# Will this change to a Trainium2 kernel pass its check?

The kernel runs 4 model parts in a row (aimv2, gmlpb, mamba370, rnnt) on the 8 cores of one Trainium2 chip. It is written with Tile and Bass and kept as a source tree under src/, which a build step joins into one file. The check builds it, runs it in the instruction-level simulator with the race detector on, and compares the outputs with a reference. The source before the change passes.

## The change

~~~diff
--- a/src/common/stream.py
+++ b/src/common/stream.py
@@ -1,17 +1,24 @@
 from src.common.arena import RING, SLOT, SLOTS
 from src.common.lanes import Lane
 from src.common.section import finished
+PIECE, WINDOW = 256 * 1024, 3
+def pieces(out, src):
+    if len(out.shape) != 3 or out.shape[0] != 128:
+        return [(out, src)]
+    n = out.shape[1]
+    step = max(1, PIECE // (2 * 128 * out.shape[2]))
+    return [(out[:, i:min(i + step, n), :], src[:, i:min(i + step, n), :]) for i in range(0, n, step)]
 class Stream:
     def __init__(self, k, loads, slots):
         self.k, self.loads, self.next = k, loads, 0
         self.lane = [Lane(k.tc, f"slot{s}") for s in range(SLOTS + 1)]
         self.slot = {load[0]: s for load, s in zip(loads, slots, strict=True)}
         self.holder, self.freed = {}, set()
-        self.credit, self.arrival = {}, {}
+        self.credit, self.arrival, self.going = {}, {}, []
         k.lanes += self.lane
         k.loose |= set(self.lane)
     def restart(self):
-        self.credit, self.arrival = {}, {}
+        self.credit, self.arrival, self.going = {}, {}, []
     def take(self, engine):
         name, shape, _ = self.loads[self.next]
         s = self.slot[name]
@@ -27,8 +34,12 @@
         while upto not in self.holder.values() or self.holder[self.slot[upto]] != upto:
             name, _, parts = self.loads[self.next]
             t, lane = self.take(k.nc.sync), self.lane[self.slot[name]]
-            for where, src in parts(k):
-                lane.dma(k.nc.sync.dma_start(out=t[where], in_=src))
+            for where, whole in parts(k):
+                for out, src in pieces(t[where], whole):
+                    if len(self.going) >= WINDOW:
+                        before, count = self.going[-WINDOW]
+                        before.hold(k.nc.sync, count)
+                    self.going.append((lane, lane.dma(k.nc.sync.dma_start(out=out, in_=src))))
             self.arrival[name] = lane.n
             finished(k, name, (lane, lane.n))
     def ready(self, engine, *names):
--- a/src/schedule.py
+++ b/src/schedule.py
@@ -11,14 +11,14 @@
 from src.rnnt.last import last
 from src.rnnt import loads as rnnt_loads
 LOADS = [*gmlpb_loads.POSITION, *aimv2_loads.FIRST, *mamba_loads.W_IN, *aimv2_loads.DOWN[0],
-         *gmlpb_loads.W_IN, gmlpb_loads.W_OUT[0], aimv2_loads.DOWN[1][0], gmlpb_loads.W_OUT[1], aimv2_loads.DOWN[1][1], mamba_loads.W_OUT[2], aimv2_loads.DOWN[1][2],
+         *gmlpb_loads.W_IN, gmlpb_loads.W_OUT[0], aimv2_loads.DOWN[1][0], gmlpb_loads.W_OUT[1], mamba_loads.W_OUT[2], *aimv2_loads.DOWN[1][1:],
          *mamba_loads.W_OUT[:2], *rnnt_loads.GATES[2:], *rnnt_loads.GATES[:2], *rnnt_loads.DENSE]
 SLOT = [*range(14), 1,
         0, 2, 3,
         4, 5, 6,
         7, 0, 2, 14,
-        8, 10, 9,
-        0, 11, 13, 12,
+        8, 10,
+        0, 9, 11, 13, 12,
         2, 7, 1, 14,
         10, 3, 13, 12, 0]
 def run(k):
~~~

## Review

The diff changes the loop that issues loads in src/common/stream.py to split loads and hold the sync engine, and reorders LOADS and SLOT in src/schedule.py. This read opens the whole of src/common/stream.py: how do take, ready and the freeing of slots order a slot's reuse?

~~~text
$ cat -n src/common/stream.py | sed -n '1,75p'
1	from src.common.arena import RING, SLOT, SLOTS
2	from src.common.lanes import Lane
3	from src.common.section import finished
4	class Stream:
5	    def __init__(self, k, loads, slots):
6	        self.k, self.loads, self.next = k, loads, 0
7	        self.lane = [Lane(k.tc, f"slot{s}") for s in range(SLOTS + 1)]
8	        self.slot = {load[0]: s for load, s in zip(loads, slots, strict=True)}
9	        self.holder, self.freed = {}, set()
10	        self.credit, self.arrival = {}, {}
11	        k.lanes += self.lane
12	        k.loose |= set(self.lane)
13	    def restart(self):
14	        self.credit, self.arrival = {}, {}
15	    def take(self, engine):
16	        name, shape, _ = self.loads[self.next]
17	        s = self.slot[name]
18	        old = self.holder.get(s)
19	        assert old is None or old in self.freed, f"{name} would overwrite {old}, which is still in use"
20	        for lane, count in self.credit.pop(s, ()):
21	            lane.hold(engine, count)
22	        self.holder[s] = name
23	        self.next += 1
24	        return self.k.place(name, RING + SLOT * s, shape)
25	    def issue(self, upto):
26	        k = self.k
27	        while upto not in self.holder.values() or self.holder[self.slot[upto]] != upto:
28	            name, _, parts = self.loads[self.next]
29	            t, lane = self.take(k.nc.sync), self.lane[self.slot[name]]
30	            for where, src in parts(k):
31	                lane.dma(k.nc.sync.dma_start(out=t[where], in_=src))
32	            self.arrival[name] = lane.n
33	            finished(k, name, (lane, lane.n))
34	    def ready(self, engine, *names):
35	        for name in names:
36	            if name in self.arrival:
37	                self.lane[self.slot[name]].hold(engine, self.arrival[name])
38	    def release(self, name, lane, count, last=True, also=()):
39	        s = self.slot[name]
40	        arrived = [(self.lane[s], self.arrival[name])] if name in self.arrival else []
41	        finished(self.k, name, *arrived, (lane, count), *also)
42	        if last:
43	            self.credit[s] = ((lane, count), *also)
44	            self.freed.add(name)
~~~

Stream.take asserts that the slot's old holder is freed and holds the engine passed to it on the slot's credits (issue passes sync); restart drops the credits and arrivals. Stream uses Lane from src/common/lanes.py and the change keeps lane.dma's return value and calls before.hold. What does Lane.dma return, what does hold wait on, and do several DMAs in flight on one lane share one count?

~~~text
$ cat -n src/common/lanes.py | sed -n '1,70p'
1	class Lane:
2	    def __init__(self, tc, name):
3	        self.sem, self.n, self.seen = tc.alloc_semaphore(name), 0, {}
4	    def restart(self):
5	        self.n, self.seen = 0, {}
6	    def __call__(self, inst, by=1):
7	        inst.then_inc(self.sem, by)
8	        self.n += by
9	        return self.n
10	    def dma(self, inst):
11	        return self(inst, 16)
12	    def hold(self, engine, count=None):
13	        count = self.n if count is None else count
14	        if count > self.seen.get(engine.engine, 0):
15	            engine.wait_ge(self.sem, count)
16	            self.seen[engine.engine] = count
17	class Ring:
18	    def __init__(self, items):
19	        self.items, self.turn = list(items), -1
20	        self.credit = [None] * len(self.items)
21	    def take(self, *engines):
22	        self.turn += 1
23	        credit = self.credit[self.turn % len(self.items)]
24	        for lane, count in credit or ():
25	            for engine in engines:
26	                lane.hold(engine, count)
27	        return self.items[self.turn % len(self.items)]
28	    def give(self, *credit):
29	        self.credit[self.turn % len(self.items)] = credit
30	class Steps:
31	    def __init__(self, k):
32	        self.k, self.at, self.reader = k, {}, {}
33	    def need(self, engine, *names):
34	        for name in names:
35	            lane, count = self.at[name]
36	            lane.hold(engine, count)
37	    def mark(self, name, lane, inst):
38	        self.at[name] = (lane, lane(inst))
39	    def take(self, engine, buffer, reader):
40	        if buffer in self.reader:
41	            self.need(engine, self.reader[buffer])
42	        self.reader[buffer] = reader
~~~

Lane.dma adds 16 and returns the running count; hold emits wait_ge on the lane's one semaphore, so pieces of one slot share a count (src/common/lanes.py:7-16). The hazards are a partial count met by a later piece, a moved load waiting on a late release, and two tensors in a slot. This read opens src/schedule.py from the diff: in which order are loads issued?

~~~text
$ cat -n src/schedule.py | sed -n '1,80p'
1	from src.aimv2 import loads as aimv2_loads
2	from src.aimv2.attention import attention
3	from src.aimv2.dense import dense
4	from src.common import exchange, outputs
5	from src.gmlpb import loads as gmlpb_loads
6	from src.gmlpb.config import RUN
7	from src.gmlpb.dense_out import dense_out
8	from src.gmlpb.spatial import spatial
9	from src.mamba370 import loads as mamba_loads
10	from src.mamba370.sequence import sequence
11	from src.rnnt.last import last
12	from src.rnnt import loads as rnnt_loads
13	LOADS = [*gmlpb_loads.POSITION, *aimv2_loads.FIRST, *mamba_loads.W_IN, *aimv2_loads.DOWN[0],
14	         *gmlpb_loads.W_IN, gmlpb_loads.W_OUT[0], aimv2_loads.DOWN[1][0], gmlpb_loads.W_OUT[1], aimv2_loads.DOWN[1][1], mamba_loads.W_OUT[2], aimv2_loads.DOWN[1][2],
15	         *mamba_loads.W_OUT[:2], *rnnt_loads.GATES[2:], *rnnt_loads.GATES[:2], *rnnt_loads.DENSE]
16	SLOT = [*range(14), 1,
17	        0, 2, 3,
18	        4, 5, 6,
19	        7, 0, 2, 14,
20	        8, 10, 9,
21	        0, 11, 13, 12,
22	        2, 7, 1, 14,
23	        10, 3, 13, 12, 0]
24	def run(k):
25	    attention(k)
26	    turn = "R e S t -> S e R t"
27	    exchange.send(k, (k["recv1a"][:], k["send1a"][:], turn), (k["recv1b"][:], k["send1b"][:], turn))
28	    dense(k)
29	    exchange.send(k, (k["recv2"][:], k["gvn"][:].rearrange("p (s f) -> p s f", s=8), f"R (t q) S f -> S (R t) q f;t={RUN}"))
30	    spatial(k)
31	    exchange.send(k, *[(k[f"recv3_{q}"][:], k[f"send3_{q}"][:], "R f S t -> S f R t") for q in range(2)])
32	    dense_out(k)
33	    exchange.send(k, (k["recv4"][:], k["send4"][:], "R p q l -> S p R q l"))
34	    arrived = k.nc.gpsimd.tensor_copy(k["ghalf"][0:1, 0:1], k["recv4"][0:1, 0, 0, 0:1])
35	    early = outputs.gather_early(k, arrived)
36	    sequence(k)
37	    exchange.send(k, *[(k[f"recv5_{f}"][:], k[f"send5_{f}"][:], "R p S l -> S p R l") for f in range(2)])
38	    arrived = k.nc.gpsimd.tensor_copy(k["ghalf"][0:1, 1:2], k["recv5_1"][0:1, 0, 0:1])
39	    with k.tc.issue_after(arrived.ins):
40	        exchange.send(k, *[(k[f"recvb_{i}"][:], k[f"sendb_{i}"][:], "R p S q l -> S p R q l") for i in range(2)])
41	    outputs.store_early(k, *early)
42	    last(k)
43	    outputs.late(k, arrived)
~~~

The diff reorders loads and splits their transfers. Which lines in src/ call issue, release, ready or restart, and which read stream.holder, freed or arrival?

~~~text
$ grep -rnE '\.(issue|release|restart|ready)\(|\.(holder|freed|arrival)\b' src
src/aimv2/down.py:10:        k.stream.ready(nc.tensor, f"down{n}{f // 8}")
src/aimv2/down.py:32:            k.stream.ready(nc.tensor, f"down{n}{f // 8}")
src/aimv2/down.py:41:            k.stream.release(f"down{n}{j}", k.pe, k.pe.n)
src/aimv2/project.py:12:            k.stream.ready(nc.tensor, f"wo{h // 4}")
src/aimv2/project.py:28:                k.stream.release(f"wo{j}", k.pe, c)
src/aimv2/dense.py:21:            k.stream.release(f"wp{h}", *sums.at[f"WS{4 * h + 3}"])
src/aimv2/dense.py:23:        k.stream.issue("wzv")
src/aimv2/dense.py:30:        k.stream.issue("wpg")
src/aimv2/dense.py:42:                k.stream.issue(ISSUE[g])
src/aimv2/dense.py:82:        k.stream.issue("wout1")
src/aimv2/attention.py:60:        k.stream.issue("wo0")
src/aimv2/attention.py:62:        k.stream.issue("up2")
src/aimv2/attention.py:104:        k.stream.issue("gate3")
src/aimv2/gate_up.py:20:            k.stream.ready(k.nc.tensor, name)
src/aimv2/gate_up.py:28:                k.stream.release(f"{m}{f // 4}", k.pe, k.pe.n)
src/aimv2/gate_up.py:30:                k.stream.release("gu5", k.pe, k.pe.n)
src/common/section.py:5:        lane.restart()
src/common/section.py:6:    k.stream.restart()
src/common/stream.py:9:        self.holder, self.freed = {}, set()
src/common/stream.py:10:        self.credit, self.arrival = {}, {}
src/common/stream.py:14:        self.credit, self.arrival = {}, {}
src/common/stream.py:18:        old = self.holder.get(s)
src/common/stream.py:19:        assert old is None or old in self.freed, f"{name} would overwrite {old}, which is still in use"
src/common/stream.py:22:        self.holder[s] = name
src/common/stream.py:27:        while upto not in self.holder.values() or self.holder[self.slot[upto]] != upto:
src/common/stream.py:32:            self.arrival[name] = lane.n
src/common/stream.py:36:            if name in self.arrival:
src/common/stream.py:37:                self.lane[self.slot[name]].hold(engine, self.arrival[name])
src/common/stream.py:40:        arrived = [(self.lane[s], self.arrival[name])] if name in self.arrival else []
src/common/stream.py:44:            self.freed.add(name)
src/gmlpb/dense_in.py:31:        k.stream.ready(nc.tensor, name)
src/gmlpb/dense_in.py:53:            k.stream.ready(nc.tensor, *[name for name, *_ in pieces])
src/gmlpb/dense_in.py:61:        k.stream.release(f"win{j}", pe, pe.n)
src/gmlpb/dense_out.py:15:        k.stream.ready(nc.tensor, "wout0", "wout1")
src/gmlpb/dense_out.py:29:            k.stream.release(f"wout{h}", pe, c)
src/gmlpb/offset.py:6:    k.stream.ready(nc.scalar, name)
src/gmlpb/position.py:7:        k.stream.ready(g, name)
src/mamba370/partial.py:13:        k.stream.ready(g, "mwos")
src/mamba370/sequence.py:22:        k.stream.issue("rin0")
src/mamba370/sequence.py:74:        k.stream.release("wf", k.pe, k.pe.n)
(56 lines in all)
~~~

The order shown is attention, dense, spatial, dense_out, sequence, last (src/schedule.py:24-43); src/aimv2/dense.py:23-82 issues up to named loads, which release their slots at src/aimv2/down.py:41 and elsewhere; section.py:5-6 restarts. This read takes lines 1-80 of src/aimv2/dense.py: which issue reaches the moved loads?

~~~text
$ cat -n src/aimv2/dense.py | sed -n '1,80p'
1	from src.aimv2 import gate_up
2	from src.aimv2.down import first_out, first_sums
3	from src.aimv2.project import Own
4	from src.common import vectors
5	from src.common.dims import ACT, GELU, LN_EXP, SILU
6	from src.common.lanes import Steps
7	from src.common.section import behind as ending, finished, section
8	from src.gmlpb import dense_in, offset
9	from src.gmlpb.loads import constants
10	from src.mamba370 import weights
11	EARLY = 4
12	ISSUE = {1: "down01", 2: "win1", 4: "win2", 5: "down10"}
13	def dense(k):
14	    nc = k.nc
15	    with section(k, "aimv2_dense"):
16	        own = Own(k)
17	        sums = Steps(k)
18	        for h in (1, 0):
19	            for c in range(4):
20	                offset.row_sum(k, sums, 4 * h + c)
21	            k.stream.release(f"wp{h}", *sums.at[f"WS{4 * h + 3}"])
22	        diagonal = offset.diagonal(k, sums)
23	        k.stream.issue("wzv")
24	        rows = constants(k, k.io[0])
25	        own.last_sums()
26	        own.sums(0)
27	        own.last_root()
28	        c = own.sums(1)
29	        k.pe.hold(nc.sync, c)
30	        k.stream.issue("wpg")
31	        ready = [own.last_turn(k.bank[6])]
32	        own.root()
33	        for lane, c in ready:
34	            lane.hold(nc.tensor, c)
35	        gate_up.ahead(k, 0, (k.bank[0], k.bank[1]))
36	        ready += own.turn((k.bank[7], k.bank[6]))
37	        gate_up.ahead(k, 1, (k.bank[2], k.bank[3]))
38	        k.stream.take(nc.vector)
39	        nc.scalar.preload_act_table_set(SILU)
40	        def behind(g):
41	            if g in ISSUE:
42	                k.stream.issue(ISSUE[g])
43	            if g == 1:
44	                weights.halves(k)
45	            if 2 <= g <= 4:
46	                weights.fold(k, g - 2)
47	        ready = gate_up.gate_up(k, ready, behind)
48	        nc.scalar.preload_act_table_set(LN_EXP)
49	        k.act(nc.scalar.activation(k["hf"][:], k["spread"][:, vectors.A_LOG], ACT.Exp))
50	        k.dve.hold(nc.tensor, ready[-2])
51	        weights.tap_diagonals(k)
52	        pieces = [(k.bank[6], slice(0, 384)), (k.bank[4], slice(384, 512))]
53	        counts = [first_sums(k, 0, bank, cols=cols, late=(gate_up.GROUPS[-1][0], ready[-1])) for bank, cols in pieces]
54	        k.io[0].hold(nc.tensor, rows)
55	        k.io[0].hold(nc.vector, rows)
56	        seconds = [k.bank[b] for b in (5, 7, 0)]
57	        dense_in.open_second(k, seconds)
58	        places = [k.bank[b] for b in (1, 2, 3, 6)]
59	        k.pool.hold(nc.tensor, diagonal)
60	        counts += [offset.product(k, i, places[i]) for i in range(3)]
61	        ready = dense_in.norm_in(k, [(lambda i=i, p=p: first_out(k, 0, *p, counts[i]), p[1]) for i, p in enumerate(pieces)], k.bank[4])
62	        nc.scalar.preload_act_table_set(GELU)
63	        k.dve.hold(nc.tensor, ready - 4)
64	        counts.append(offset.product(k, 3, places[3]))
65	        engines = ((nc.scalar, k.act), (nc.vector, k.dve))
66	        added = [offset.product_out(k, i, places[i], counts[2 + i], *engines[i % 2]) for i in range(4)]
67	        finished(k, "goff", *added[2:])
68	        done = dense_in.second_half(k, ready, seconds)
69	        nc.scalar.preload_act_table_set(LN_EXP)
70	        c = dense_in.norm_second(k, done)
71	        ready = dense_in.rstd_second(k, c)
72	        send = dense_in.scale_second(k, ready)
73	        finished(k, "gvn", (k.dve, send))
74	        nc.scalar.preload_act_table_set(GELU)
75	        banks = [k.bank[b] for b in (3, 1, 2)]
76	        for lane, c in added:
77	            lane.hold(nc.tensor, c)
78	        counts = dense_in.first_half(k, banks)
79	        pairs = (k.bank[6], k.bank[4]), seconds[0:2]
80	        sums = gate_up.later(k, 0, pairs[0])
~~~

src/aimv2/dense.py:42 issues to down10 at group 5 and line 82 issues to wout1; the loads that changed places, mamba W_OUT[2] and DOWN[1][1], stand after wout1 and come with a later issue. src/schedule.py takes wout0 and wout1 from src/gmlpb/loads.py. This read opens that file: which shapes and parts do its loads have, so how many pieces does each split into?

~~~text
$ cat -n src/gmlpb/loads.py | sed -n '1,40p'
1	from src.common.dims import A, AB, ABC, rows_a
2	from src.gmlpb.config import DIM, HALF, OURS, T
3	ALL = slice(None)
4	def _w_in(j):
5	    return lambda k: [(ALL, k.ins["gmlpb_w_in0"][:, 1024 * j:1024 * j + 1024].rearrange("(k p) n -> p k n", p=128))]
6	def _w_pos(h):
7	    def parts(k):
8	        w = k.ins["gmlpb_w_pos0"]
9	        out = [((slice(0, A), c), rows_a(w, T)[4 * h + c]) for c in range(4)]
10	        for lo, n in ((A, 4), (AB, 32)):
11	            rows = w[480:512, :] if n == 4 else w[512:768, :]
12	            out.append((slice(lo, lo + n), rows.rearrange("(c r) s -> r c s", c=8)[:, 4 * h:4 * h + 4]))
13	        return out
14	    return parts
15	def _w_out(h):
16	    def parts(k):
17	        w = k.ins["gmlpb_w_out0"]
18	        whole, pairs = w.rearrange("(c f) n -> f c n", f=OURS)[0:128], w.rearrange("(j h f) n -> h f j n", h=2, f=OURS)[:, 128:192]
19	        if h == 0:
20	            return [(ALL, whole[:, 0:6])]
21	        return [((ALL, slice(0, 2)), whole[:, 6:8]), *[((slice(64 * i, 64 * i + 64), slice(2, 6)), pairs[i]) for i in range(2)]]
22	    return parts
23	POSITION = [(f"wp{h}", [ABC, 4, T], _w_pos(h)) for h in range(2)]
24	W_IN = [(f"win{j}", [128, 4, 1024], _w_in(j)) for j in (1, 2, 0)]
25	W_OUT = [(f"wout{h}", [128, 6, DIM], _w_out(h)) for h in range(2)]
26	def constants(k, lane):
27	    ins, row, start = k.ins, k["brow"], k.nc.sync.dma_start
28	    lane.dma(start(out=row[32:33, :], in_=ins["gmlpb_b_in0"].unsqueeze(0)[:, HALF:2 * HALF]))
29	    lane.dma(start(out=row[96:97, 0:512], in_=ins["gmlpb_b_out0"].unsqueeze(0)))
30	    return lane.n
~~~

src/gmlpb/loads.py:5,24 gives win tensors of 128 x 4 x 1024 from one transfer, so pieces makes 4 transfers on one lane, and the fourth hold waits for the first's count with the second and third in flight. What do the docs say about a wait on a partial count of several DMAs on one semaphore?

~~~text
$ grep -rnE '([Ss]emaphore.*(race|DMA|dma|queue|partial))|(DMA.*(out of order|in order|complete|completion))' docs
(library or docs, not printed)
~~~

The docs answer: engines/05-dma-engines.md:152 says that with two DMAs in flight on one semaphore, a wait for a partial multiple of 16 can pass before the earlier one landed. Does the simulator's race detector report such a wait, and in which words? The search covers lib/concourse for semaphore races and for waits that several increments can meet.

~~~text
$ grep -rnE '([Ss]emaphore|sem).*(race|racy|ambiguous|in flight|unordered)|[Ss]emaphore race' lib/concourse
(library or docs, not printed)
~~~

The result named no report of a partial count; lib/concourse/bass_interp.py:4482 speaks of programs without races. Which lines of lib/concourse define the race detector itself?

~~~text
$ grep -rnE '[Rr]ace.?[Dd]etect|detect_race|RaceKind|SemRace|semaphore_race|races_found|sem_wait_race' lib/concourse
(library or docs, not printed)
~~~

The search pointed to lib/concourse/race_detector.pyi, class RaceDetector at line 112, and to bass.py:1412, where detection is on by default. This read takes the stub from line 1: does it say that a wait met by increments not ordered with one another is an error?

~~~text
$ cat -n lib/concourse/race_detector.pyi | sed -n '1,75p'
(library or docs, not printed)
~~~

The stub does not state the rule, though race_detector.pyi:42 declares SemaphoreRace as a kind of race. Open beside the partial count is the moved mamba W_OUT[2]: src/schedule.py puts it before DOWN[1][1:]. src/aimv2/down.py:10-41 readies and releases the down tensors. Which waits and releases there free a slot?

~~~text
$ cat -n src/aimv2/down.py | sed -n '1,60p'
1	from src.common.dims import ABC, ALU, D
2	from src.common.pe import Feed
3	from src.common.section import finished
4	TILES = 22
5	def first_pieces(k, n, bank, lo=0, hi=TILES, cols=slice(0, 512), late=(TILES, 0)):
6	    nc = k.nc
7	    for f in range(lo, hi):
8	        if f == late[0]:
9	            k.dve.hold(nc.tensor, late[1])
10	        k.stream.ready(nc.tensor, f"down{n}{f // 8}")
11	        last = nc.tensor.matmul(bank[0:ABC, cols], k["hid"][:, f, 0:ABC], k[f"down{n}{f // 8}"][:, f % 8, cols], start=f == lo, stop=f == hi - 1)
12	        if f == hi - 1:
13	            k.pe(last)
14	        yield
15	def first_sums(k, *args, **kwargs):
16	    Feed(first_pieces(k, *args, **kwargs)).drain()
17	    return k.pe.n
18	def first_part(k, bank, count):
19	    k.pe.hold(k.nc.vector, count)
20	    finished(k, ["x1_0", "x1p"], (k.dve, k.dve(k.nc.vector.tensor_tensor(k["x1p"][:], bank[0:ABC, :], k["x1_0"][:, 512:1024], ALU.add))))
21	def first_out(k, n, bank, cols=slice(0, 512), count=None):
22	    k.pe.hold(k.nc.vector, count)
23	    place = slice(512 * n + cols.start, 512 * n + cols.stop)
24	    x = k["x1p"][:, cols] if n else k["x1_0"][:, place]
25	    c = k.dve(k.nc.vector.tensor_tensor(k["y0_0"][:, place], bank[0:ABC, cols], x, ALU.add))
26	    finished(k, "y0_0", (k.dve, c))
27	    return c
28	def rest_sums(k, bank, lo, hi):
29	    nc = k.nc
30	    for f in range(lo, hi):
31	        for n in range(2):
32	            k.stream.ready(nc.tensor, f"down{n}{f // 8}")
33	            last = nc.tensor.matmul(bank[D * n:D * n + D, :], k["hid"][:, f, ABC:ABC + D], k[f"down{n}{f // 8}"][:, f % 8, :], start=f == lo, stop=f == hi - 1)
34	        if f == hi - 1:
35	            k.pe(last)
36	        if f % 2:
37	            yield
38	def release(k, *pieces):
39	    for j in pieces:
40	        for n in range(2):
41	            k.stream.release(f"down{n}{j}", k.pe, k.pe.n)
42	def rest_out(k, bank, count, name):
43	    k.pe.hold(k.nc.vector, count)
44	    finished(k, name, (k.dve, k.dve(k.nc.vector.tensor_tensor(k[name][:], bank[:], k["x1_1"][:], ALU.add))))
~~~

src/common/section.py:5-6 restarts each lane and the stream, and Stream adds its lanes to k.loose, so the going list and its counts must be dropped at the same place. What does a section restart reset, and what becomes of a loose lane?

~~~text
$ cat -n src/common/section.py | sed -n '1,60p'
1	from contextlib import contextmanager
2	@contextmanager
3	def section(k, name):
4	    for lane in k.lanes:
5	        lane.restart()
6	    k.stream.restart()
7	    k.used, k.early, done = {}, {}, {}
8	    with k.tc.tile_critical(name=name, done=done):
9	        yield
10	        ends = [(lane, lane.n) for lane in k.lanes if lane.n and lane not in k.loose]
11	        for tensor_name, tensor in k.used.items():
12	            for lane, count in k.early.get(tensor_name, ends):
13	                done.setdefault((lane.sem, count), []).append(tensor[:])
14	        for lane in k.lanes:
15	            if lane.n:
16	                done.setdefault((lane.sem, lane.n), [])
17	    k.used = None
18	def finished(k, names, *at):
19	    last = {}
20	    for lane, count in at:
21	        last[lane] = max(count, last.get(lane, 0))
22	    at = tuple(last.items())
23	    for n in [names] if isinstance(names, str) else names:
24	        k.early[n] = at
25	def behind(k):
26	    t = k["scrap"]
27	    k.dve(k.nc.vector.memset(t[0:1, 0:1], 0.0))
28	    k.act(k.nc.scalar.copy(t[32:33, 0:1], k["eps"][32:33, :]))
29	    if k.pool.n:
30	        k.pool.hold(k.nc.gpsimd)
31	        k.pool(k.nc.gpsimd.memset(t[64:65, 0:1], 0.0))
~~~

The last lines answer the restart question in part: section.py:4-16 resets lane counts and lists the final count of each lane with a count in done; what becomes of the semaphore values was not shown. down.py:38-41 releases both halves of a down piece on k.pe; slot 0 and slot 9 stay open. The partial count on one lane weighs most. Does the check report it?

## Verdict

1. The change splits three-dimensional, 128-partition loads into pieces, makes sync wait before a piece for the piece three earlier, and moves mamba W_OUT[2] before DOWN[1][1:].
2. Before, Stream.issue put no wait on sync between transfers except the credits in take (stream.py:20-21), and ready waited for the load's final count (stream.py:32, 37).
3. Now gmlpb/loads.py:5 and 24 give each win load 128 x 4 x 1024 in one part. step is 262144 // (2 * 128 * 1024) = 1, so it becomes four pieces on one slot lane. Each adds 16 to that lane's one semaphore (lanes.py:7-11).
4. Before piece four, sync waits for piece one's count, base + 16 (lanes.py:15). Pieces two and three are already issued on the same semaphore, with no wait for either. Their increments can meet it; engines/05-dma-engines.md:152 states that such a wait can pass early. This likely fires; race_detector.pyi:42 has a SemaphoreRace class, though its rule was not seen.
5. Readers still wait for the final count, so data arrival stays guarded.
6. Restart: going is emptied with the lane counts (section.py:4-6), so no stale count is held.
7. Open: the moved load may wait on a late release of its slot, and its slot sharing was not worked through; take asserts the old holder is freed (stream.py:19). Both weigh less.

Forecast: semaphore race.

## The check

~~~text
tile_stack_aimv2_gmlpb_mamba370_rnnt.py: 51 modules, 2280 lines
E   concourse.bass_interp.WorkerRaceCondition: Worker process crashed during simulation: 1 (exit code 1), 2 (exit code 1), 3 (exit code 1), 4 (exit code 1), 5 (exit code 1), 6 (exit code 1), 7 (exit code 1), 8 (exit code 1)
E   Worker 1 raised bass_rust.SemaphoreRace: SP (I-139) waits for semaphore $121 slot0 >= 16, which can be met by SP (I-135) (incremented it to 16) and also by SP (I-137) (incremented it to 48): on hardware the wait may pass after either.
E   (The other workers' errors are in this exception's `raised`, and on stderr.)
1 failed
~~~

## Finding the cause

The check answered yes: wait I-139 for slot0 >= 16 can be met by I-135 and by I-137, the partial count named in the trace. A cure could give pieces lanes of their own, taken in turn. Which lines in src/ read a stream's lanes, arrival or credit, or use loose or slot lanes, and so would have to follow?

~~~text
$ grep -rnE 'stream\.(lane|take|arrival|credit|slot|going|holder)|loose|Stream\(|k\.lanes|\.lanes\b|alloc_semaphore' src
src/main.py:25:    k.stream = Stream(k, schedule.LOADS, schedule.SLOT)
src/aimv2/dense.py:6:from src.common.lanes import Steps
src/aimv2/dense.py:38:        k.stream.take(nc.vector)
src/aimv2/attention.py:8:from src.common.lanes import Steps
src/aimv2/gate_up.py:2:from src.common.lanes import Ring
src/common/section.py:4:    for lane in k.lanes:
src/common/section.py:10:        ends = [(lane, lane.n) for lane in k.lanes if lane.n and lane not in k.loose]
src/common/section.py:14:        for lane in k.lanes:
src/common/kit.py:3:from src.common.lanes import Lane
src/common/kit.py:24:        self.lanes = [*self.engine_lanes, *self.io]
src/common/kit.py:25:        self.loose = set(self.io)
src/common/stream.py:2:from src.common.lanes import Lane
src/common/stream.py:18:        k.lanes += self.lane
src/common/stream.py:19:        k.loose |= set(self.lane)
src/common/lanes.py:3:        self.sem, self.n, self.seen = tc.alloc_semaphore(name), 0, {}
src/mamba370/sequence.py:3:from src.common.lanes import Steps
~~~

The question of the moved load stays open: whether mamba W_OUT[2] in its new place waits on a late release. Which lines in src/ name issue calls, the loads mwo and the down tensors, and the release calls after src/aimv2/dense.py:82?

~~~text
$ grep -rnE 'stream\.(issue|release)|release\(k|mwo|W_OUT|DOWN|down\{' src
src/aimv2/down.py:10:        k.stream.ready(nc.tensor, f"down{n}{f // 8}")
src/aimv2/down.py:11:        last = nc.tensor.matmul(bank[0:ABC, cols], k["hid"][:, f, 0:ABC], k[f"down{n}{f // 8}"][:, f % 8, cols], start=f == lo, stop=f == hi - 1)
src/aimv2/down.py:32:            k.stream.ready(nc.tensor, f"down{n}{f // 8}")
src/aimv2/down.py:33:            last = nc.tensor.matmul(bank[D * n:D * n + D, :], k["hid"][:, f, ABC:ABC + D], k[f"down{n}{f // 8}"][:, f % 8, :], start=f == lo, stop=f == hi - 1)
src/aimv2/down.py:38:def release(k, *pieces):
src/aimv2/down.py:41:            k.stream.release(f"down{n}{j}", k.pe, k.pe.n)
src/aimv2/project.py:28:                k.stream.release(f"wo{j}", k.pe, c)
src/aimv2/dense.py:21:            k.stream.release(f"wp{h}", *sums.at[f"WS{4 * h + 3}"])
src/aimv2/dense.py:23:        k.stream.issue("wzv")
src/aimv2/dense.py:30:        k.stream.issue("wpg")
src/aimv2/dense.py:42:                k.stream.issue(ISSUE[g])
src/aimv2/dense.py:82:        k.stream.issue("wout1")
src/aimv2/attention.py:60:        k.stream.issue("wo0")
src/aimv2/attention.py:62:        k.stream.issue("up2")
src/aimv2/attention.py:104:        k.stream.issue("gate3")
src/aimv2/loads.py:14:DOWN = [[(f"down{n}{j}", [128, 8, 512], _down(n, j, cnt)) for j, cnt in enumerate((8, 8, 6))] for n in range(2)]
src/aimv2/gate_up.py:28:                k.stream.release(f"{m}{f // 4}", k.pe, k.pe.n)
src/aimv2/gate_up.py:30:                k.stream.release("gu5", k.pe, k.pe.n)
src/schedule.py:13:LOADS = [*gmlpb_loads.POSITION, *aimv2_loads.FIRST, *mamba_loads.W_IN, *aimv2_loads.DOWN[0],
src/schedule.py:14:         *gmlpb_loads.W_IN, gmlpb_loads.W_OUT[0], aimv2_loads.DOWN[1][0], gmlpb_loads.W_OUT[1], mamba_loads.W_OUT[2], *aimv2_loads.DOWN[1][1:],
src/schedule.py:15:         *mamba_loads.W_OUT[:2], *rnnt_loads.GATES[2:], *rnnt_loads.GATES[:2], *rnnt_loads.DENSE]
src/gmlpb/dense_in.py:61:        k.stream.release(f"win{j}", pe, pe.n)
src/gmlpb/dense_out.py:29:            k.stream.release(f"wout{h}", pe, c)
src/gmlpb/loads.py:25:W_OUT = [(f"wout{h}", [128, 6, DIM], _w_out(h)) for h in range(2)]
src/mamba370/partial.py:13:        k.stream.ready(g, "mwos")
src/mamba370/partial.py:15:            last = g.tensor_scalar(k["mwos"][:, f], k["mwos"][:, f], column(k, "own_g_o", 2)[:, f:f + 1], None, ALU.mult)
src/mamba370/partial.py:22:        last = nc.tensor.matmul(k.bank[number][:], k["mwos"][:, f, 128 * t:128 * t + 128], k[f"send5_{f}"][:].rearrange("p c l -> p (c l)"), start=f == 0, stop=f == 1)
src/mamba370/sequence.py:22:        k.stream.issue("rin0")
src/mamba370/sequence.py:74:        k.stream.release("wf", k.pe, k.pe.n)
src/mamba370/sequence.py:111:        k.stream.issue("rin1")
src/mamba370/sequence.py:126:        k.stream.release("mwos", *s.at["Y3"])
src/mamba370/own.py:37:    k.stream.ready(k.nc.tensor, "mwo0", "mwo1")
src/mamba370/own.py:43:                last = mm(k, out[:, t], k[f"mwo{tile // 8}"][:, tile % 8, 128 * t:128 * t + 128], k["mg"][:, f, c, :], f == c == t == 0, f == 1 and c == 7)
src/mamba370/own.py:48:                        k.stream.release(f"mwo{h}", k.pe, k.pe.n)
src/mamba370/weights.py:19:    k.stream.release(name, dve, dve(last), last=part > 0)
src/mamba370/loads.py:14:W_OUT = [*[(f"mwo{h}", [128, 8, 512], _out(h)) for h in range(2)], ("mwos", [128, 2, 512], _own)]
src/rnnt/drive.py:25:        k.stream.release(f"rin{h}", pe, pe.n)
src/rnnt/last.py:33:                k.stream.issue(LOADS[i])
src/rnnt/last.py:45:                release(k, 0, 1, 2)
src/rnnt/loop.py:61:        k.stream.release(f"rback{h}", pe, pe.n)
(41 lines in all)
~~~

The lists answer both questions: dense.py:38 calls take, and after dense.py:82 the next issues are sequence.py:22 (rin0) and sequence.py:111 (rin1), with mwos released at sequence.py:126. This read opens sequence.py: what stands before the rin0 issue?

~~~text
$ cat -n src/mamba370/sequence.py | sed -n '10,80p'
10	from src.mamba370.project import Project, in_order
11	from src.rnnt import drive, loop
12	from src.rnnt.loads import biases
13	EXP = "exp_and_others"
14	def sequence(k):
15	    nc, bank = k.nc, k.bank
16	    act, dve = (nc.scalar, k.act), (nc.vector, k.dve)
17	    with section(k, "mamba_sequence"):
18	        s = Steps(k)
19	        p, mix, part = Project(k, s), Mix(k, s, bank[5:7]), Partial(k, s)
20	        in_order(k, s)
21	        s.need(nc.sync, "in4")
22	        k.stream.issue("rin0")
23	        rows = biases(k, k.io[0])
24	        p.dense("3", bank[1])
25	        steps.sizes(k, s, bank[7])
26	        part.gain()
27	        p.evac("3", *dve)
28	        p.dense("2", bank[2])
29	        steps.logs(k, s, bank[7])
30	        nc.scalar.preload_act_table_set(EXP)
31	        p.dense("0", bank[0])
32	        p.evac("2", *dve)
33	        steps.softplus(k, s)
34	        steps.run(k, s, bank[7])
35	        p.dense("1", bank[1], "E3")
36	        p.evac("0", *act)
37	        steps.parts(k, s, bank[7])
38	        steps.rows(k, s, bank[7])
39	        p.evac("1", *act)
40	        p.conv("2", bank[3])
41	        steps.rows_out(k, s, bank[7])
42	        p.conv("3", bank[4])
43	        p.tanh("2")
44	        mix.spread(0)
45	        p.silu("2")
46	        mix.spread(1)
47	        p.tanh("3")
48	        mix.cut(0)
49	        p.conv("1", bank[3], "U2")
50	        p.silu("3")
51	        mix.near(0)
52	        mix.cut(1)
53	        p.conv("0", bank[4], "U3")
54	        p.tanh("1")
55	        mix.near(1)
56	        link.links(k, s, [bank[2], bank[0], bank[7]])
57	        p.silu("1")
58	        p.tanh("0")
59	        p.dense("z1", bank[1], "E1")
60	        link.diagonal(k, s)
61	        mix.far(0)
62	        p.silu("0")
63	        link.behind(k, s)
64	        mix.acc = bank[3:5]
65	        mix.spread(2)
66	        mix.skip(0, "U1")
67	        link.turn_values(k, s, bank[7], "behind")
68	        mix.far(1)
69	        mix.cut(2)
70	        mix.join(0)
71	        mix.spread(3)
72	        mix.skip(1, "U0")
73	        p.dense("z0", bank[2], "behind")
74	        k.stream.release("wf", k.pe, k.pe.n)
75	        p.tanh("z1")
76	        link.values(k, s, bank[7])
77	        mix.near(2)
78	        mix.product(0)
79	        mix.cut(3)
80	        mix.join(1)
~~~

sequence.py:17-22 shows no release between section entry and the rin0 issue, and section.py:6 has dropped credits, so the moved load likely meets no late release there. The proven fault is the shared slot lane. This patch gives pieces three lanes in turn: does the check then report any race, and does the moved load cause another failure?

The message names SP (I-139) waiting for slot0 >= 16, which I-135 (to 16) or I-137 (to 48) can meet. In src/common/stream.py the new loop holds sync on going[-WINDOW], the count of the piece three earlier. All pieces of one load signal the one lane of its slot, and each adds 16 (lanes.py:10-11). The three pieces issued first bring slot0 to 16, 32 and 48 with nothing ordering their completions, and the wait before the fourth asks for 16. The added before.hold line set it off: before the change ready waited for a load's final count. The cure keeps pieces and window but lets pieces signal WINDOW lanes in turn, each piece issued after its lane's earlier one has landed; readers wait for the counts of these lanes.

~~~diff
--- a/src/common/stream.py
+++ b/src/common/stream.py
@@ -1,4 +1,4 @@
-from src.common.arena import RING, SLOT, SLOTS
+from src.common.arena import RING, SLOT
 from src.common.lanes import Lane
 from src.common.section import finished
 PIECE, WINDOW = 256 * 1024, 3
@@ -11,14 +11,14 @@
 class Stream:
     def __init__(self, k, loads, slots):
         self.k, self.loads, self.next = k, loads, 0
-        self.lane = [Lane(k.tc, f"slot{s}") for s in range(SLOTS + 1)]
+        self.lane = [Lane(k.tc, f"piece{i}") for i in range(WINDOW)]
         self.slot = {load[0]: s for load, s in zip(loads, slots, strict=True)}
         self.holder, self.freed = {}, set()
-        self.credit, self.arrival, self.going = {}, {}, []
+        self.credit, self.arrival, self.turn = {}, {}, 0
         k.lanes += self.lane
         k.loose |= set(self.lane)
     def restart(self):
-        self.credit, self.arrival, self.going = {}, {}, []
+        self.credit, self.arrival, self.turn = {}, {}, 0
     def take(self, engine):
         name, shape, _ = self.loads[self.next]
         s = self.slot[name]
@@ -33,23 +33,22 @@
         k = self.k
         while upto not in self.holder.values() or self.holder[self.slot[upto]] != upto:
             name, _, parts = self.loads[self.next]
-            t, lane = self.take(k.nc.sync), self.lane[self.slot[name]]
+            t = self.take(k.nc.sync)
             for where, whole in parts(k):
                 for out, src in pieces(t[where], whole):
-                    if len(self.going) >= WINDOW:
-                        before, count = self.going[-WINDOW]
-                        before.hold(k.nc.sync, count)
-                    self.going.append((lane, lane.dma(k.nc.sync.dma_start(out=out, in_=src))))
-            self.arrival[name] = lane.n
-            finished(k, name, (lane, lane.n))
+                    lane = self.lane[self.turn % WINDOW]
+                    lane.hold(k.nc.sync)
+                    lane.dma(k.nc.sync.dma_start(out=out, in_=src))
+                    self.turn += 1
+            self.arrival[name] = [(lane, lane.n) for lane in self.lane if lane.n]
+            finished(k, name, *self.arrival[name])
     def ready(self, engine, *names):
         for name in names:
-            if name in self.arrival:
-                self.lane[self.slot[name]].hold(engine, self.arrival[name])
+            for lane, count in self.arrival.get(name, ()):
+                lane.hold(engine, count)
     def release(self, name, lane, count, last=True, also=()):
         s = self.slot[name]
-        arrived = [(self.lane[s], self.arrival[name])] if name in self.arrival else []
-        finished(self.k, name, *arrived, (lane, count), *also)
+        finished(self.k, name, *self.arrival.get(name, ()), (lane, count), *also)
         if last:
             self.credit[s] = ((lane, count), *also)
             self.freed.add(name)
~~~

The check likely passes: each of the three piece lanes has at most one transfer in flight, so a wait on it can be met by one increment alone, and readers wait for the lanes' counts. The least certain part is the moved load, whose slot history was not fully read.

~~~text
tile_stack_aimv2_gmlpb_mamba370_rnnt.py: 51 modules, 2279 lines
Relative error of output 0 in the simulator: 3.613e-03
Relative error of output 1 in the simulator: 5.555e-03
Relative error of output 2 in the simulator: 7.398e-03
Relative error of output 3 in the simulator: 8.639e-03
1 passed
~~~

The fix was run again with one part left out at a time (lines of the changed kernel):
- src/common/stream.py:1: not needed, the check passes without it.
- src/common/stream.py:14: not needed, the check passes without it.
- src/common/stream.py:17: not needed, the check passes without it.
- src/common/stream.py:21: needed; without it: E   AttributeError: 'common_stream__Stream' object has no attribute 'turn'
- src/common/stream.py:36: not needed, the check passes without it.
- src/common/stream.py:39: needed; without it: E   TypeError: 'int' object is not iterable
- src/common/stream.py:47: needed; without it: E   TypeError: '>' not supported between instances of 'list' and 'int'
- src/common/stream.py:51: needed; without it: E   TypeError: '>' not supported between instances of 'int' and 'list'

What is left of the fix, which passes:

~~~diff
--- a/src/common/stream.py
+++ b/src/common/stream.py
@@ -18,7 +18,7 @@
         k.lanes += self.lane
         k.loose |= set(self.lane)
     def restart(self):
-        self.credit, self.arrival, self.going = {}, {}, []
+        self.credit, self.arrival, self.turn = {}, {}, 0
     def take(self, engine):
         name, shape, _ = self.loads[self.next]
         s = self.slot[name]
@@ -36,20 +36,19 @@
             t, lane = self.take(k.nc.sync), self.lane[self.slot[name]]
             for where, whole in parts(k):
                 for out, src in pieces(t[where], whole):
-                    if len(self.going) >= WINDOW:
-                        before, count = self.going[-WINDOW]
-                        before.hold(k.nc.sync, count)
-                    self.going.append((lane, lane.dma(k.nc.sync.dma_start(out=out, in_=src))))
-            self.arrival[name] = lane.n
-            finished(k, name, (lane, lane.n))
+                    lane = self.lane[self.turn % WINDOW]
+                    lane.hold(k.nc.sync)
+                    lane.dma(k.nc.sync.dma_start(out=out, in_=src))
+                    self.turn += 1
+            self.arrival[name] = [(lane, lane.n) for lane in self.lane if lane.n]
+            finished(k, name, *self.arrival[name])
     def ready(self, engine, *names):
         for name in names:
-            if name in self.arrival:
-                self.lane[self.slot[name]].hold(engine, self.arrival[name])
+            for lane, count in self.arrival.get(name, ()):
+                lane.hold(engine, count)
     def release(self, name, lane, count, last=True, also=()):
         s = self.slot[name]
-        arrived = [(self.lane[s], self.arrival[name])] if name in self.arrival else []
-        finished(self.k, name, *arrived, (lane, count), *also)
+        finished(self.k, name, *self.arrival.get(name, ()), (lane, count), *also)
         if last:
             self.credit[s] = ((lane, count), *also)
             self.freed.add(name)
~~~

## Why

In src/common/stream.py the change made sync wait for the transfer three earlier, while all transfers of one load signalled their slot's lane, 16 each. The check raised SemaphoreRace: the wait for slot0 >= 16 can be met by I-135 (to 16) and I-137 (to 48). The message names no load; slot 0's first is wp0, whose six transfers stay unsplit, and the hold before its fourth asks for 16. With three lanes in turn, sync held to a lane's last count before its reuse, the check passed, splitting and new load order kept.

In these runs a wait for one transfer's count failed when later transfers on its semaphore were issued without awaiting it; waiting for a load's final count on its slot lane held, as did issuing each transfer after its lane's previous one had landed.

Read before the verdict: src/common/stream.py:1-75, src/common/lanes.py:1-70, src/schedule.py:1-80, src/aimv2/dense.py:1-80, src/gmlpb/loads.py:1-40, lib/concourse/race_detector.pyi:1-75, src/aimv2/down.py:1-60, src/common/section.py:1-60.
